# Will this change to a Trainium2 kernel pass its check?

The kernel runs 3 model parts in a row (swinl, fnetl, tinyllama) on the 8 cores of one Trainium2 chip. It is written with Tile and Bass and kept as a source tree under src/, which a build step joins into one file. The check builds it, runs it in the instruction-level simulator with the race detector on, and compares the outputs with a reference. The source before the change passes.

## The change

~~~diff
--- a/src/schedule.py
+++ b/src/schedule.py
@@ -16,7 +16,7 @@
 from src.tinyllama.run import llama
 STAGES = ["s_load", "s_qkv", "s_attn", "s_proj", "s_up", "s_down", "s_out",
           "f_mix", "f_norm", "f_up", "f_down", "f_end", "t_norm", "t_up", "t_down", "t_end"]
-EXCHANGES = ["att", "h2", "part0", "part1", "y", "x", "pq0", "pq1", "hc", "hr", "fc", "fr", "tn", "tx", "fy", "tp", "ty"]
+EXCHANGES = ["att", "h2", "part0", "part1", "y", "x", "pq0", "pq1", "hc", "hr", "fc", "fr", "tn", "tx", "fy", "tp", "ty"] + [f"{a}{r}" for a in "jk" for r in range(1, 8)] + ["pl"]
 def make_plan(vec):
     plan = Plan(STAGES)
     plan_consts(plan, STAGES[0], STAGES[-1])
--- a/src/swinl/plan.py
+++ b/src/swinl/plan.py
@@ -41,5 +41,8 @@
     for n in range(2):
         plan.add(f"s_part_in{n}", [P, c.HALF], BF, first, "s_down")
     plan.add("s_y_all", [P, 8, c.D], BF, first, "t_end")
-    return ["s_att_in", "s_h2_in", "s_part_in0", "s_part_in1", "s_y_all"]
+    for x in "jk":
+        for r in range(1, 8):
+            plan.add(f"s_probe_{x}{r}", [P, 32], BF, first, "t_end")
+    return [f"s_probe_{x}{r}" for x in "jk" for r in range(1, 8)] + ["s_att_in", "s_h2_in", "s_part_in0", "s_part_in1", "s_y_all"]
 
--- a/src/swinl/run.py
+++ b/src/swinl/run.py
@@ -23,6 +23,20 @@
     s_qkv.norm_in(net)
     first.turn(net)
     build_flip(net)
+from concourse.replica_groups import get_cc_xor_peer_info
+def probe(net, x, src, order):
+    for i in order:
+        for arm in net.tc.SwitchCoreId([ENG.Pool], n=128):
+            rank = arm.logical % 8
+            if rank == i:
+                peer = get_cc_xor_peer_info(arm.logical, rank)
+                net.ex.cc.remote_dma(net[f"s_probe_{x}{i}"][:], src, remote_sem=net.ex.sem(f"{x}{i}"), local_sem=net.ex.sem("pl"), pid=peer.peer_pid,
+                                   routing_id=peer.peer_routing_id, dma_engine_mask=peer.peer_dma_mask)
+                net.ex.gains[f"{x}{i}"] = peer.peer_dma_mask.bit_count()
+    for i in order:
+        for arm in net.tc.SwitchCoreId([ENG.Pool], n=128):
+            if arm.logical % 8 == 0:
+                net.ex.cc.wait_inc(net.ex.sem(f"{x}{i}"), net.ex.gains[f"{x}{i}"], block_collective=True)
 def swin(net, stream):
     ex = net.ex
     _, early, late, last = net.vec.groups
@@ -56,6 +70,7 @@
     attend.soften(net, 1, 3)
     sent = s_proj.peer_tokens(net)
     ex.swap("att", net["s_att_in"][:], net["s_att"][:])
+    probe(net, "j", net["flip"][:, 0:32], (1, 4, 5, 2, 3, 6, 7))
     stream.issue("fnet", f_load.load_mix(net) + f_load.load_mlp(net), gate=sent)
     preload(net, ACT.Gelu_apprx_tanh)
     for g in (2, 3):
@@ -77,6 +92,7 @@
     for n in range(2):
         s_mlp.partial(net, n)
         ex.swap(f"part{n}", net[f"s_part_in{n}"][:], net[f"s_part{n}"][:])
+    probe(net, "k", net["flip"][:, 0:32], (1, 4, 5, 2, 3, 6, 7))
     s_mlp.own(net, 1, slice(0, 8))
     s_mlp.finish(net, 0)
     s_mlp.own(net, 1, slice(8, None))
~~~

## Review

The change adds two probe rounds of remote_dma to src/swinl/run.py. What does src/swinl/run.py hold around the two probe sites, and which instructions stand before and after them?

~~~text
$ cat -n src/swinl/run.py | sed -n '1,80p'
1	from src.common.banks import ALL_BANKS
2	from src.common.base import ACT, ENG
3	from src.common.consts import build_first, build_flip, build_rest, build_zeros
4	from src.common.filler import warm
5	from src.common.tables import preload
6	from src.fnetl import load as f_load
7	from src.swinl import attend, config as s_config, load as s_load, mlp as s_mlp, proj as s_proj, qkv as s_qkv
8	from src.tinyllama import config as t_config, load as t_load
9	def start(net, stream):
10	    first, early, late, _ = net.vec.groups
11	    qkv = s_load.load_qkv(net)
12	    build_zeros(net)
13	    net.read_core([ENG.PE, ENG.DVE, ENG.Pool])
14	    stream.issue("first", s_load.load_x(net) + qkv[:1] + early.loads(net) + qkv[1:])
15	    preload(net, ACT.Exp)
16	    stream.issue("bias", first.loads(net) + s_load.load_bias(net, 0) + s_load.load_bias(net, 1), queue=net.nc.scalar)
17	    build_first(net)
18	    for name, n in (("s_bo", s_config.D), ("s_bd", s_config.D), ("t_got", 8 * t_config.OUT)):
19	        s_load.clear(net, name, n)
20	    stream.issue("attention", s_load.load_wo(net) + s_load.load_rows(net) + late.loads(net))
21	    stream.issue("mlp", s_load.load_mlp(net))
22	    warm(net, 11)
23	    s_qkv.norm_in(net)
24	    first.turn(net)
25	    build_flip(net)
26	def swin(net, stream):
27	    ex = net.ex
28	    _, early, late, last = net.vec.groups
29	    dve, act = net.nc.vector.tensor_copy, net.nc.scalar.copy
30	    s_qkv.turn_in(net)
31	    s_load.spread_bias(net, 0, 2, act, slice(0, 4))
32	    s_qkv.project_q(net, 0, lambda: early.turn(net))
33	    s_load.spread_bias(net, 0, 1, dve)
34	    s_qkv.project_q(net, 1)
35	    s_load.spread_bias(net, 0, 2, dve, slice(4, 8))
36	    s_load.spread_bias(net, 0, 3, dve)
37	    s_qkv.project_k(net, 0)
38	    s_qkv.project_k(net, 1)
39	    s_load.spread_bias(net, 1, 2, act)
40	    s_qkv.project_k(net, 2)
41	    s_load.spread_bias(net, 1, 3, act)
42	    s_qkv.project_v(net, 0)
43	    s_load.spread_bias(net, 1, 1, dve)
44	    build_rest(net)
45	    net.banks.use(s_config.ATTEND_BANKS)
46	    attend.soften(net, 0, 0)
47	    s_qkv.project_q(net, 2)
48	    attend.soften(net, 0, 1)
49	    s_qkv.project_v(net, 1)
50	    attend.soften(net, 0, 2)
51	    stream.issue("cos", f_load.load_rows(net) + last.loads(net))
52	    for g, later in enumerate([(0, 3), (1, 0), (1, 1), (1, 2)]):
53	        attend.turn(net, 0, g, g == 1)
54	        attend.soften(net, *later)
55	    attend.mix(net, 0, lambda: attend.turn(net, 1, 0, True), lambda: attend.turn(net, 1, 1))
56	    attend.soften(net, 1, 3)
57	    sent = s_proj.peer_tokens(net)
58	    ex.swap("att", net["s_att_in"][:], net["s_att"][:])
59	    stream.issue("fnet", f_load.load_mix(net) + f_load.load_mlp(net), gate=sent)
60	    preload(net, ACT.Gelu_apprx_tanh)
61	    for g in (2, 3):
62	        attend.turn(net, 1, g)
63	    attend.mix(net, 1, lambda: s_proj.open_x1(net), lambda: [s_proj.add_peer(net, "s_att_in", n, False) for n in range(2)])
64	    net.banks.use([b for b in ALL_BANKS if b not in s_config.X1_BANKS])
65	    stream.issue("gate", t_load.load_gate(net) + t_load.load_up(net)[:2])
66	    late.turn(net)
67	    s_proj.own_tokens(net)
68	    warm(net, 12)
69	    s_proj.norm_mid(net)
70	    warm(net, 2)
71	    ex.swap("h2", net["s_h2_in"][:], net["s_h2T"][:])
72	    s_mlp.up(net, 1)
73	    s_mlp.own(net, 0)
74	    last.turn(net)
75	    net.nc.gpsimd.memset(net.tile("f_mix0")[:], 0.0)
76	    s_mlp.up(net, 0)
77	    for n in range(2):
78	        s_mlp.partial(net, n)
79	        ex.swap(f"part{n}", net[f"s_part_in{n}"][:], net[f"s_part{n}"][:])
80	    s_mlp.own(net, 1, slice(0, 8))
~~~

The listing, taken before the change, shows the att swap at line 58 and the part swaps at line 79; the diff places probe j after the first and probe k after the loop of the second. Which files define swap and gains, and where do sem, wait_inc, remote_dma, SwitchCoreId and EXCHANGES appear in src?

~~~text
$ grep -rnE 'gains|\.sem\(|wait_inc|remote_dma|SwitchCoreId|EXCHANGES|def swap|block_collective' src
src/schedule.py:19:EXCHANGES = ["att", "h2", "part0", "part1", "y", "x", "pq0", "pq1", "hc", "hr", "fc", "fr", "tn", "tx", "fy", "tp", "ty"]
src/schedule.py:36:        net.ex = ex = Exchange(net, EXCHANGES, [net.tile(n) for n in received])
src/common/exchange.py:8:        self.gains = {}
src/common/exchange.py:16:        return self.cc.remote_dma_broadcast_einops(every, mine, remote_sem=self.sem(name), repeat="R p f -> S p R f")
src/common/exchange.py:18:        return self.cc.remote_dma_broadcast_einops(every, mine, remote_sem=self.sem(name), repeat="R p f -> S (R p) f")
src/common/exchange.py:20:        return self.cc.remote_dma_broadcast_einops(got, sent, remote_sem=self.sem(name), rearrange="R P S F -> S P R F")
src/common/exchange.py:22:        return self.cc.wait_inc(self.sem(name), count, acquire=list(buffers), block_collective=block)
src/common/exchange.py:24:        gains = {}
src/common/exchange.py:25:        for arm in self.net.tc.SwitchCoreId([ENG.Pool], n=128):
src/common/exchange.py:33:                self.cc.remote_dma(dst, src, remote_sem=self.sem(name), local_sem=self.sem("sent"), pid=peer.peer_pid,
src/common/exchange.py:35:            gains[rank] = len(pieces) * peer.peer_dma_mask.bit_count()
src/common/exchange.py:36:        self.gains[name] = self.gains.get(name, 0) + sum(gains.values())
src/common/exchange.py:37:        for rank, n in gains.items():
src/common/exchange.py:39:    def swap(self, name, dst, src):
src/common/exchange.py:44:        self.cc.wait_inc(self.sem("sent"), count, acquire_for_writing=list(sources), block_collective=True)
src/common/exchange.py:47:        for arm in self.net.tc.SwitchCoreId([ENG.Pool], n=128):
src/common/exchange.py:48:            self.cc.wait_inc(self.sem("sent"), self.sent[arm.logical % CORES], block_collective=True)
src/tinyllama/run.py:24:        ex.wait("y", ex.gains["y"], net["s_y_all"][:])
src/tinyllama/run.py:26:        ex.wait("fy", ex.gains["fy"], net["f_rows_r"][:])
src/tinyllama/run.py:28:        ex.wait("ty", ex.gains["ty"], rows[:])
~~~

The grep showed def swap, the assignments of gains, uses of sem and the wait_inc calls in src/common/exchange.py, and waits by gains at src/tinyllama/run.py lines 24, 26 and 28. How does Exchange create semaphores, order the sends and end them?

~~~text
$ cat -n src/common/exchange.py | sed -n '1,60p'
1	from concourse.replica_groups import get_cc_xor_peer_info
2	from src.common.base import CORES, ENG, GROUPS
3	class Exchange:
4	    def __init__(self, net, names, buffers):
5	        self.net, self.slot = net, {n: i for i, n in enumerate([*names, "sent"])}
6	        self.held = net.tc.collective(replica_groups=GROUPS, sems=len(self.slot), shared_outs=[b[:] for b in buffers])
7	        self.cc = self.held.__enter__()
8	        self.gains = {}
9	        self.sent = dict.fromkeys(range(CORES), 0)
10	        self.from_others = 3 * 16 + 4 * 8
11	    def close(self):
12	        self.held.__exit__(None, None, None)
13	    def sem(self, name):
14	        return self.cc.sems[self.slot[name]]
15	    def gather(self, name, every, mine):
16	        return self.cc.remote_dma_broadcast_einops(every, mine, remote_sem=self.sem(name), repeat="R p f -> S p R f")
17	    def gather_rows(self, name, every, mine):
18	        return self.cc.remote_dma_broadcast_einops(every, mine, remote_sem=self.sem(name), repeat="R p f -> S (R p) f")
19	    def turn(self, name, got, sent):
20	        return self.cc.remote_dma_broadcast_einops(got, sent, remote_sem=self.sem(name), rearrange="R P S F -> S P R F")
21	    def wait(self, name, count, *buffers, block=False):
22	        return self.cc.wait_inc(self.sem(name), count, acquire=list(buffers), block_collective=block)
23	    def send_pieces(self, name, pieces_of, to):
24	        gains = {}
25	        for arm in self.net.tc.SwitchCoreId([ENG.Pool], n=128):
26	            rank = arm.logical % CORES
27	            pieces = pieces_of(rank)
28	            if not pieces:
29	                continue
30	            target = to(rank) if callable(to) else to
31	            peer = get_cc_xor_peer_info(arm.logical, rank ^ target)
32	            for dst, src in pieces:
33	                self.cc.remote_dma(dst, src, remote_sem=self.sem(name), local_sem=self.sem("sent"), pid=peer.peer_pid,
34	                                   routing_id=peer.peer_routing_id, dma_engine_mask=peer.peer_dma_mask)
35	            gains[rank] = len(pieces) * peer.peer_dma_mask.bit_count()
36	        self.gains[name] = self.gains.get(name, 0) + sum(gains.values())
37	        for rank, n in gains.items():
38	            self.sent[rank] += n
39	    def swap(self, name, dst, src):
40	        self.send_pieces(name, lambda r: [(dst, src)], lambda r: r ^ 1)
41	        self.wait(name, 16, dst)
42	    def ended(self, *sources):
43	        (count,) = set(self.sent.values())
44	        self.cc.wait_inc(self.sem("sent"), count, acquire_for_writing=list(sources), block_collective=True)
45	        self.sent = dict.fromkeys(self.sent, 0)
46	    def settle(self):
47	        for arm in self.net.tc.SwitchCoreId([ENG.Pool], n=128):
48	            self.cc.wait_inc(self.sem("sent"), self.sent[arm.logical % CORES], block_collective=True)
~~~

The grep named src/schedule.py line 36 as the place where Exchange receives the tile list. How does schedule.py build the received list and the order of stages?

~~~text
$ cat -n src/schedule.py | sed -n '1,70p'
1	from src.common.arena import Plan
2	from src.common.consts import plan_consts
3	from src.common.exchange import Exchange
4	from src.common.net import Net
5	from src.common.pipeline import Pipeline
6	from src.common.stream import Stream
7	from src.common.vectors import Vectors, VectorSet
8	from src.fnetl import config as f_config
9	from src.fnetl.plan import plan_fnetl, receive_fnetl
10	from src.fnetl.run import fnet
11	from src.swinl import config as s_config
12	from src.swinl.plan import plan_swinl, receive_swinl
13	from src.swinl.run import start, swin
14	from src.tinyllama import config as t_config
15	from src.tinyllama.plan import plan_tinyllama, receive_tinyllama
16	from src.tinyllama.run import llama
17	STAGES = ["s_load", "s_qkv", "s_attn", "s_proj", "s_up", "s_down", "s_out",
18	          "f_mix", "f_norm", "f_up", "f_down", "f_end", "t_norm", "t_up", "t_down", "t_end"]
19	EXCHANGES = ["att", "h2", "part0", "part1", "y", "x", "pq0", "pq1", "hc", "hr", "fc", "fr", "tn", "tx", "fy", "tp", "ty"]
20	def make_plan(vec):
21	    plan = Plan(STAGES)
22	    plan_consts(plan, STAGES[0], STAGES[-1])
23	    vec.plan(plan, STAGES[0], STAGES[-1])
24	    for add in (plan_swinl, plan_fnetl, plan_tinyllama):
25	        add(plan)
26	    received = [name for add in (receive_swinl, receive_fnetl, receive_tinyllama) for name in add(plan, STAGES[0])]
27	    return plan, received
28	def run(tc, ins, outs):
29	    vec = VectorSet(Vectors("vf", **s_config.FIRST), Vectors("va", **s_config.EARLY), Vectors("vb", **s_config.LATE), Vectors("vc", tile=f_config.VECTORS + t_config.VECTORS))
30	    plan, received = make_plan(vec)
31	    with tc.manual_schedule():
32	        net = Net(tc, ins, outs, plan)
33	        net.vec = vec
34	        stream, net.pipeline = Stream(net), Pipeline(net)
35	        start(net, stream)
36	        net.ex = ex = Exchange(net, EXCHANGES, [net.tile(n) for n in received])
37	        swin(net, stream)
38	        fnet(net, stream)
39	        llama(net, stream)
40	        ex.close()
41	        net.close()
~~~

exchange.py and schedule.py showed one collective with a semaphore per name plus "sent", and line 48 that settles "sent" per core. Hazards named now: more semaphores, an unwaited "pl" and reuse of its source, and core 0 blocking. Where does lib/concourse define the peer information and the collective calls?

~~~text
$ grep -rnE 'get_cc_xor_peer_info|def remote_dma|def wait_inc|def collective|class .*Collective|block_collective' lib/concourse
(library or docs, not printed)
~~~

The grep pointed to lib/concourse/tile.py lines 603 to 806 and 1108, and lib/concourse/open_sends.py line 656. What does the collective context in tile.py say about slots, local semaphores and the end of a collective?

~~~text
$ cat -n lib/concourse/tile.py | sed -n '603,682p'
(library or docs, not printed)
~~~

The same grep pointed to lib/concourse/open_sends.py line 656, a message about unfinished sends. Which rule does this part of open_sends.py enforce, and which sends does it count as open?

~~~text
$ cat -n lib/concourse/open_sends.py | sed -n '600,679p'
(library or docs, not printed)
~~~

The read lines show that a local semaphore leaves source reuse to the kernel, and that its sends must be waited on Pool before a ring reset. Where is the tile flip planned, written, read and freed in src?

~~~text
$ grep -rnE 'flip|def rebase|tc\.If|tc\.For_i|tc\.Switch\(|tile_critical|settle\(|\.ended\(' src
src/swinl/run.py:3:from src.common.consts import build_first, build_flip, build_rest, build_zeros
src/swinl/run.py:25:    build_flip(net)
src/swinl/attend.py:15:        nc.tensor.matmul(out[:, s, :], net["flip"][:], bias, start=s % 2 == 0, stop=False, skip_group_check=True)
src/common/stream.py:13:            with tc.tile_critical(name=f"load_{name}_{lo}", done=done):
src/common/consts.py:8:    plan.add("flip", [P, P], BF, first, last)
src/common/consts.py:18:def build_flip(net):
src/common/consts.py:19:    nc, flip = net.nc, net.tile("flip")
src/common/consts.py:20:    nc.gpsimd.memset(flip[:], 0.0)
src/common/consts.py:21:    nc.gpsimd.affine_select(out=flip[:], in_=flip[:], compare_op=ALU.not_equal, fill=1.0, base=1 - P,
src/common/exchange.py:46:    def settle(self):
src/common/pipeline.py:9:        with tc.tile_critical(name=name, done=done):
src/tinyllama/run.py:22:    ex.settle()
src/tinyllama/run.py:23:    with net.tc.If(net.pid == 0):
src/fnetl/run.py:13:    ex.ended(*(net[n][:] for n in ("s_att", "s_h2T", "s_part0", "s_part1")))
~~~

flip is planned in consts.py line 8 and written in build_flip. The grep also showed a tc.If at src/tinyllama/run.py line 23 behind a settle. What does that branch hold, and which sends surround it?

~~~text
$ cat -n src/tinyllama/run.py | sed -n '1,60p'
1	from itertools import chain
2	from src.common.filler import warm, weave
3	from src.fnetl import norm as f_norm
4	from src.fnetl.run import hand_over
5	from src.swinl import mlp as s_mlp
6	from src.tinyllama import config as t_config, mlp as t_mlp
7	def down_steps(net):
8	    t, got, part = t_config.T, net["t_got"], net.tile("t_part")
9	    for s in t_config.SLOTS:
10	        t_mlp.down(net, s)
11	        net.ex.send_pieces("tp", lambda r: [(got[:t, r, :], part[:t, s, :])] if r != s else [], s)
12	        yield 0
13	def llama(net, stream):
14	    ex = net.ex
15	    t_mlp.apply_gain(net)
16	    weave(chain(t_mlp.hidden(net), down_steps(net)), hand_over(net, stream))
17	    t, got, rows = t_config.T, net["t_got"], net["t_y_all"]
18	    ex.wait("tp", ex.from_others, got[:])
19	    warm(net, 10)
20	    t_mlp.finish(net)
21	    ex.send_pieces("ty", lambda r: [(rows[:t, r, :], rows[:t, 0, :])] if r else [], 0)
22	    ex.settle()
23	    with net.tc.If(net.pid == 0):
24	        ex.wait("y", ex.gains["y"], net["s_y_all"][:])
25	        s_mlp.store(net)
26	        ex.wait("fy", ex.gains["fy"], net["f_rows_r"][:])
27	        f_norm.store(net)
28	        ex.wait("ty", ex.gains["ty"], rows[:])
29	        t_mlp.store(net)
~~~

No line read so far shows where a semaphore count above the ring limit or a DMA still counting at the end is refused. Which lines of lib/concourse speak of waiting at the kernel end for local semaphores or of ring slots running out?

~~~text
$ grep -rnE 'collective sem|semaphores_left|local_sem.*(end|never|kernel|reset)|(end|reset|clear).*local_sem|out of semaphores|No (free|more) sem' lib/concourse
(library or docs, not printed)
~~~

The "pl" slot gets no wait_inc in the change, so its clear is the open point. What does lib/concourse/bass_interp.py do at the end of a program with semaphores, clears and DMAs that still count?

~~~text
$ grep -rnE 'end of (the |a )?(program|kernel|run)|[Nn]onzero|not zero|left (nonzero|at)|outstanding|pending.*(dma|sem)|RangeClear|range_clear|clear_sem|sem_clear|semaphore.*(race|clear)' lib/concourse/bass_interp.py
(library or docs, not printed)
~~~

The grep pointed to lib/concourse/bass_interp.py line 5491, which acts on check_outstanding_dma. What does that check require of DMAs such as the "pl" sends at the end of the run?

~~~text
$ cat -n lib/concourse/bass_interp.py | sed -n '5440,5508p'
(library or docs, not printed)
~~~

bass_interp.py lines 5479 to 5492 showed a program-end check that, with a race detector and check_outstanding_dma set, raises on a DMA increment no engine of that core waited for. Open: the slot limit. Does the changed kernel end with unwaited increments on "pl"?

## Verdict

1. The change adds 14 SBUF tiles, 15 semaphore names and two rounds in which ranks 1 to 7 send 32 columns of flip to rank 0, counted on "pl" at the sender.
2. Source and destinations: flip is planned from first to last stage (consts.py line 8), and the build_flip lines that write it run in start, ahead of the probes. Each probe tile has its own name, lives from first stage to t_end and gets one sender. No overwrite was found.
3. Arrivals: each j or k slot has one sender and one wait on core 0. Sends stand ahead of that wait on Pool, and the swap wait does not set block_collective, so no cycle was found. A count that differed by chip stays open.
4. Slots: 17 + 14 + 1 names and "sent" make 33. A refusal stays open.
5. Local counts: before, every point-to-point send counted on "sent", which ended and settle (exchange.py lines 42 to 48, tinyllama/run.py line 22) await. The probe counts on "pl", outside self.sent, and the change adds no wait for it.
6. This weighs most: bass_interp.py lines 5479 to 5492, with a race detector and check_outstanding_dma set, raise at program end on a DMA increment that no engine of the core waited for. Ranks 1 to 7 likely end so, an increment unordered with any wait.

Forecast: semaphore race.

## The check

~~~text
tile_stack_swinl_fnetl_tinyllama.py: 40 modules, 1325 lines
E   concourse.bass_interp.WorkerRaceCondition: Worker process crashed during simulation: 2 (exit code 1), 3 (exit code 1), 4 (exit code 1), 5 (exit code 1), 6 (exit code 1), 7 (exit code 1), 8 (exit code 1)
E   Worker 2 raised bass_rust.SemaphoreRace: Pool (I-14049) clears semaphore 146:collective_31_88 from 32 to 0 but is not ordered after these increments of it, which may then land after it:
E     Pool (I-725) (incremented it to 16)
E     Pool (I-1769) (incremented it to 32)
E   (The other workers' errors are in this exception's `raised`, and on stderr.)
1 failed
~~~

## Finding the cause

The check raised SemaphoreRace on worker 2: Pool clears collective_31 from 32 to 0 while the increments from I-725 and I-1769 are unordered with the clear. Index 31 is "pl" by the order of EXCHANGES. Do the other workers name the same semaphore, with which counts, and does any name another?

~~~text
$ grep -rnE 'clears semaphore|incremented it to|RaceCondition|SemaphoreRace' check.log
29:bass_rust.SemaphoreRace: Pool (I-14049) clears semaphore 146:collective_31_88 from 16 to 0 but is not ordered after these increments of it, which may then land after it:
45:bass_rust.SemaphoreRace: Pool (I-14049) clears semaphore 146:collective_31_88 from 32 to 0 but is not ordered after these increments of it, which may then land after it:
61:bass_rust.SemaphoreRace: Pool (I-14049) clears semaphore 146:collective_31_88 from 16 to 0 but is not ordered after these increments of it, which may then land after it:
77:bass_rust.SemaphoreRace: Pool (I-14049) clears semaphore 146:collective_31_88 from 32 to 0 but is not ordered after these increments of it, which may then land after it:
93:bass_rust.SemaphoreRace: Pool (I-14049) clears semaphore 146:collective_31_88 from 16 to 0 but is not ordered after these increments of it, which may then land after it:
109:bass_rust.SemaphoreRace: Pool (I-14049) clears semaphore 146:collective_31_88 from 16 to 0 but is not ordered after these increments of it, which may then land after it:
125:bass_rust.SemaphoreRace: Pool (I-14049) clears semaphore 146:collective_31_88 from 32 to 0 but is not ordered after these increments of it, which may then land after it:
141:E   concourse.bass_interp.WorkerRaceCondition: Worker process crashed during simulation: 2 (exit code 1), 3 (exit code 1), 4 (exit code 1), 5 (exit code 1), 6 (exit code 1), 7 (exit code 1), 8 (exit code 1)
142:E   Worker 2 raised bass_rust.SemaphoreRace: Pool (I-14049) clears semaphore 146:collective_31_88 from 32 to 0 but is not ordered after these increments of it, which may then land after it:
143:E     Pool (I-725) (incremented it to 16)
144:E     Pool (I-1769) (incremented it to 32)
~~~

check.log answered that the seven races name the same semaphore, collective_31, with totals of 32 on three cores and 16 on four, and no other semaphore. Those are two probes of 16 or of 8 increments each. Does one Pool wait per sending core in settle, for the sum of its two gains, order the clear after the increments?

The message names collective_31, which is "pl": 17 old names and 14 j and k names stand before it in EXCHANGES. probe in src/swinl/run.py passes local_sem=net.ex.sem("pl") to each remote_dma, so each rank from 1 to 7 raises its own "pl" by the mask count in round j and again in round k: 16 + 16 = 32 or 8 + 8 = 16. The change adds no wait_inc on "pl", and settle in src/common/exchange.py waits for "sent". Pool I-14049 therefore clears "pl" with nothing ordering it after those increments. Core 0's waits on the arrival slots did not order that clear after those increments. Rank 0 sends no probe, and worker 1 is not among the crashed workers.

~~~diff
--- a/src/common/exchange.py
+++ b/src/common/exchange.py
@@ -45,5 +45,8 @@
         self.sent = dict.fromkeys(self.sent, 0)
     def settle(self):
         for arm in self.net.tc.SwitchCoreId([ENG.Pool], n=128):
-            self.cc.wait_inc(self.sem("sent"), self.sent[arm.logical % CORES], block_collective=True)
+            rank = arm.logical % CORES
+            self.cc.wait_inc(self.sem("sent"), self.sent[rank], block_collective=True)
+            if rank:
+                self.cc.wait_inc(self.sem("pl"), self.gains[f"j{rank}"] + self.gains[f"k{rank}"], block_collective=True)
 
~~~

The check likely passes: Pool on each of ranks 1 to 7 waits for 32 or 16 on "pl" in settle, ahead of the final clear, and the probes' place and sends stay unchanged. The remaining risk is a further fault that the seven races hid, such as one on core 0.

~~~text
tile_stack_swinl_fnetl_tinyllama.py: 40 modules, 1328 lines
Relative error of output 0 in the simulator: 4.279e-03
Relative error of output 1 in the simulator: 5.290e-03
Relative error of output 2 in the simulator: 6.776e-03
1 passed
~~~

## Why

In src/swinl/run.py, probe gives each remote_dma local_sem "pl", so ranks 1 to 7 each raise their own "pl" in rounds j and k. The change adds no wait on "pl"; settle in src/common/exchange.py waited for "sent". Workers 2 to 8 crashed, and their seven SemaphoreRace reports all name collective_31, which is "pl" by its place in EXCHANGES: Pool's I-14049 clears it, on worker 2 without an order after the increments from I-725 and I-1769. The patch adds to settle, on each of ranks 1 to 7, one Pool wait on "pl" for the sum of the j and k gains; with the probes unchanged, the check passed.

In these runs "sent", which settle waited for, held, while "pl" failed without a wait and held once settle waited for it too.

Read before the verdict: src/swinl/run.py:1-80, src/common/exchange.py:1-60, src/schedule.py:1-70, lib/concourse/tile.py:603-682, lib/concourse/open_sends.py:600-679, src/tinyllama/run.py:1-60, lib/concourse/bass_interp.py:5440-5508.
